# Will this change to a Trainium2 kernel pass its check?

The kernel runs 3 model parts in a row (eva02, sana, gemma270) on the 8 cores of one Trainium2 chip. It is written with Tile and Bass and kept as a source tree under src/, which a build step joins into one file. The check builds it, runs it in the instruction-level simulator with the race detector on, and compares the outputs with a reference. The source before the change passes.

## The change

~~~diff
--- a/src/eva02/hidden.py
+++ b/src/eva02/hidden.py
@@ -42,7 +42,7 @@
         v = open_own(env, part)
     s.hold(s.pe, s.pe.sig(v), ar.pairs[1])
     s.reads(env.rows.tile)
-    spin(nc, s, ar, 0, env.consts.ident, t["h2T"][:].rearrange("p a b -> p (a b)")[:, 0:512], 8, [])
+    spin(nc, s, ar, 0, env.consts.ident, t["h2T"][:].rearrange("p a b -> p (a b)")[:, 0:512], 9, [])
     par = turned(env, s, t, 1, m[1], ready[1], [4, 5], keys, (s.act, s.dve))
     par.pair(0)
     par.pair(1)
--- a/src/eva02/mlp_in.py
+++ b/src/eva02/mlp_in.py
@@ -17,8 +17,12 @@
         out = ar.bank(bank)[:, 0:cols.stop - cols.start]
         env.rows.open(c.ones, out, "e_b_o", cols)
         nc.tensor.matmul(out, c.ident, t["x_own"][:, cols], start=False, stop=False)
-    cache.turn_keys(env, s, t, 0, [4, 5], lanes=(s.act, s.dve))
-    env.stream.lift("mix", s, s.pe, spin(nc, s, ar, 3, c.ident, t["x_own"][:, 0:512], 3, [(s.dve, env.vec_a.ready)]))
+    keys = cache.Keys(env, s, t, 0, [4, 5], lanes=(s.act, s.dve))
+    while keys.left:
+        keys.group()
+        keys.group()
+        n = spin(nc, s, ar, 3, c.ident, t["x_own"][:, 0:512], 3, [(s.dve, env.vec_a.ready)])
+    env.stream.lift("mix", s, s.pe, n)
 def out_projection(env, s, t):
     nc, ar = env.nc, env.arena
     norm = RowNorm(env, s, "e_m", EPS)
--- a/src/eva02/own_norm.py
+++ b/src/eva02/own_norm.py
@@ -7,18 +7,19 @@
 from src.eva02.tables import expand, turn_angles
 def loads(env, s, t, g):
     nc, c = env.nc, env.consts
+    x = lambda q, i: q.dma_start(out=t["x4"][:, i], in_=g("x")[i * 128:i * 128 + 128, :]).then_inc(env.sem(f"x{i}"), 16)
     for i in range(4):
-        nc.sync.dma_start(out=t["x4"][:, i], in_=g("x")[i * 128:i * 128 + 128, :]).then_inc(env.sem(f"x{i}"), 16)
+        x((nc.sync, nc.scalar)[i % 2], i)
+    c.load(nc.scalar)
     nc.scalar.preload_act_table_set("abs_reciprocal_sqrt_and_small")
-    c.load(nc.scalar)
     env.vec_n.load(s, nc.scalar, False)
+    env.stream.pump(s, 1)
     pid = nc.sync.partition_id()
     for i, n in enumerate(("cos", "sin")):
         for part in range(2):
             first = pid % 2 * 512 if part == 0 else 512 - pid % 2 * 512
             src = g(n)[bass.ds(first, 512), :].rearrange("(t p) c -> p t c", p=128)
             nc.sync.dma_start(out=t["angles"][:, i, part * 4:part * 4 + 4], in_=src).then_inc(env.sem(f"angles{i}"), 16)
-    env.stream.pump(s, 1)
     nc.sync.dma_start(out=t["x_own"][:], in_=g("x")[bass.ds(pid // 2 * 128, 128), :]).then_inc(env.sem("x_own"), 16)
     env.vec_a.load(s, nc.sync, True)
     env.rows.load(nc.sync)
~~~

## Review

The change touches own_norm.py, mlp_in.py and hidden.py: load order and queues, key turning with spins, and one spin count. What do the lines of src/eva02/own_norm.py set up for the x loads, their semaphores and the pump?

~~~text
$ cat -n src/eva02/own_norm.py | sed -n '1,80p'
1	import concourse.bass as bass
2	from src.common.linear import accumulate
3	from src.common.norm import RowNorm
4	from src.common.ops import ADD, MULT
5	from src.common.warm import spin
6	from src.eva02.config import EPS, half
7	from src.eva02.tables import expand, turn_angles
8	def loads(env, s, t, g):
9	    nc, c = env.nc, env.consts
10	    for i in range(4):
11	        nc.sync.dma_start(out=t["x4"][:, i], in_=g("x")[i * 128:i * 128 + 128, :]).then_inc(env.sem(f"x{i}"), 16)
12	    nc.scalar.preload_act_table_set("abs_reciprocal_sqrt_and_small")
13	    c.load(nc.scalar)
14	    env.vec_n.load(s, nc.scalar, False)
15	    pid = nc.sync.partition_id()
16	    for i, n in enumerate(("cos", "sin")):
17	        for part in range(2):
18	            first = pid % 2 * 512 if part == 0 else 512 - pid % 2 * 512
19	            src = g(n)[bass.ds(first, 512), :].rearrange("(t p) c -> p t c", p=128)
20	            nc.sync.dma_start(out=t["angles"][:, i, part * 4:part * 4 + 4], in_=src).then_inc(env.sem(f"angles{i}"), 16)
21	    env.stream.pump(s, 1)
22	    nc.sync.dma_start(out=t["x_own"][:], in_=g("x")[bass.ds(pid // 2 * 128, 128), :]).then_inc(env.sem("x_own"), 16)
23	    env.vec_a.load(s, nc.sync, True)
24	    env.rows.load(nc.sync)
25	    env.vec_b.load(s, nc.sync, False)
26	def run(env, s, t, g):
27	    nc, ar, c = env.nc, env.arena, env.consts
28	    loads(env, s, t, g)
29	    c.start(s)
30	    norms, xh_read = {}, {}
31	    def statistics(i):
32	        norms[i] = RowNorm(env, s, ("e_a", "e_a2")[i % 2], EPS)
33	        s.dve.wait_dma(env.sem(f"x{i}"), 16)
34	        for h in range(2):
35	            norms[i].chunk(t["x4"][:, i, half(h)])
36	        norms[i].finish()
37	    def turn(i):
38	        xh = t["xh"][:, i % 2]
39	        if i > 1:
40	            s.dve.wait(s.pe, xh_read[i - 2])
41	        s.pe.wait(*norms[i].apply(xh, t["x4"][:, i]))
42	        for k in range(8):
43	            v = nc.tensor.transpose(ar.bank16(i)[:, k * 128:k * 128 + 128], xh[:, k * 128:k * 128 + 128], c.ident)
44	        xh_read[i] = s.pe.sig(v)
45	        s.act.wait(s.pe, xh_read[i])
46	        a = s.act.sig(nc.scalar.copy(t[f"a{i}"][:].rearrange("p k c -> p (k c)"), ar.bank16(i)))
47	        s.hold(s.act, a, t[f"a{i}"], *([ar.pairs[i // 2]] if i % 2 else []))
48	    s.pool.sig(nc.gpsimd.memset(t["m_row"][:], 0.0))
49	    s.hold(s.pool, s.pool.sig(nc.gpsimd.memset(t["parts"][:], 0.0)), t["parts"])
50	    expand(env, s, t)
51	    statistics(0)
52	    statistics(1)
53	    ready = c.cast(s)
54	    s.pe.wait(s.dve, ready)
55	    warm = lambda n: spin(nc, s, ar, 3, c.ident, c.half[:].rearrange("p a b -> p (a b)"), n, [])
56	    turn(0)
57	    warm(4)
58	    statistics(2)
59	    turn(1)
60	    env.vec_n.transpose(s, c.ident, ready, 7, lane=s.act)
61	    turn_angles(env, s, t, 0)
62	    warm(1)
63	    statistics(3)
64	    turn(2)
65	    s.dve.wait(s.act, env.vec_n.ready)
66	    b16 = s.dve.sig(nc.vector.tensor_copy(t["bias16"][:], env.vec_n.cols[:, 8:16]))
67	    s.pe.wait(s.act, env.vec_n.ready)
68	    n = turn_angles(env, s, t, 1)
69	    turn(3)
70	    s.hold(s.pe, n, ar.pairs[2], ar.pairs[3], t["expand"])
71	    s.hold(s.dve, b16, t["bias16"])
72	    s.uses(t["m_row"], t["x4"], t["xh"], t["x_own"], env.rows.tile, t["angles"])
73	def biases(env, s, t):
74	    nc, ar, v, w = env.nc, env.arena, env.vec_n, env.stream.peek(0)
75	    load, _ = env.stream.take(s)
76	    for i in range(3):
77	        x = accumulate(nc, s, ar.bank(1)[:, i:i + 1], [(w[:, i, k, :], t["bias16"][:, k:k + 1]) for k in range(8)])
78	    p = s.pe.sig(x)
79	    def add():
80	        s.dve.wait(s.pe, p)
~~~

What do the lines of src/eva02/mlp_in.py do around turn_keys, the spin and the lift of mix, and which banks do they hold?

~~~text
$ cat -n src/eva02/mlp_in.py | sed -n '1,80p'
1	from src.common.linear import accumulate
2	from src.common.norm import RowNorm
3	from src.common.turn import Turner
4	from src.common.warm import spin
5	from src.eva02.config import CHUNK, EPS, OUT_PARTS
6	from src.eva02.gate import products
7	from src.gemma270 import cache
8	def open_residual(env, s, t):
9	    nc, ar, c = env.nc, env.arena, env.consts
10	    env.rows.wait(s)
11	    s.pe.wait_dma(env.sem("x_own"), 16)
12	    env.vec_a.transpose(s, c.ident, 0, 3)
13	    env.vec_b.transpose(s, c.ident, 0, 2, lane=s.act)
14	    for cols, bank in OUT_PARTS:
15	        if bank == 2:
16	            s.pe.wait(s.act, env.vec_b.ready)
17	        out = ar.bank(bank)[:, 0:cols.stop - cols.start]
18	        env.rows.open(c.ones, out, "e_b_o", cols)
19	        nc.tensor.matmul(out, c.ident, t["x_own"][:, cols], start=False, stop=False)
20	    cache.turn_keys(env, s, t, 0, [4, 5], lanes=(s.act, s.dve))
21	    env.stream.lift("mix", s, s.pe, spin(nc, s, ar, 3, c.ident, t["x_own"][:, 0:512], 3, [(s.dve, env.vec_a.ready)]))
22	def out_projection(env, s, t):
23	    nc, ar = env.nc, env.arena
24	    norm = RowNorm(env, s, "e_m", EPS)
25	    loads = [env.stream.take(s) for _ in range(3)]
26	    for cols, bank in OUT_PARTS:
27	        out = ar.bank(bank)[:, 0:cols.stop - cols.start]
28	        p = s.pe.sig(accumulate(nc, s, out, [(t["own"][:, k, :], loads[k // 3][1][:, k % 3, cols]) for k in range(8)], opened=True))
29	        norm.chunk(out, (s.pe, p))
30	    for n, _ in loads:
31	        env.stream.give(s, n, p)
32	    norm.finish()
33	    spin(nc, s, ar, 3, env.consts.ident, t["own"][:].rearrange("p a b -> p (a b)")[:, 0:512], 7, [])
34	    return norm
35	def second_norm(env, s, t, norm):
36	    s.act.wait(s.dve, env.vec_a.ready)
37	    s.dve.wait(s.dve, env.vec_a.ready)
38	    nc, ar, xh, v, pair = env.nc, env.arena, t["xh_m"], env.vec_a, env.arena.pairs[0]
39	    q = [norm.apply(xh[:, a:b], pair[:, a:b]) for a, b in ((0, 256), (256, 512), (512, 896))]
40	    q.append(norm.apply(xh[:, 896:1024], ar.bank(2)[:, 0:128]))
41	    tiles = [(xh[:, k * 128:k * 128 + 128], q[(0, 0, 1, 1, 2, 2, 2, 3)[k]], v("e_g_m", k), v("e_b_m", k), t["h2T"][:, k, :]) for k in range(8)]
42	    turner = Turner(nc, s, ar, env.consts.ident, tiles, [3, 6, 7, 3], lanes=(s.act, s.dve))
43	    turner.pair(0)
44	    turner.pair(1)
45	    env.normed = q[3]
46	    return turner
47	def run(env, s, t):
48	    open_residual(env, s, t)
49	    turner = second_norm(env, s, t, out_projection(env, s, t))
50	    loads = {}
51	    products(env, s, t, loads, 0, 2, turner)
52	    s.uses(t["own"], t["x_own"], t["xh_m"], t["b_gu"])
53	    s.reads(env.consts.half, env.vec_a.cols, env.rows.tile)
54	    return loads
~~~

The lines show four x loads on the sync queue, constants on scalar, and mix lifted from a spin on bank 3 after turn_keys with banks 4 and 5. Where are Keys, turn_keys, group, spin, lift, pump and Stream defined and used?

~~~text
$ grep -rnE 'turn_keys|Keys\(|class |def spin|spin\(|def lift|\.lift\(|def pump|\.pump\(|\.group\(|def group|\.left' src
src/sana/layer.py:8:    keys = cache.turn_keys(env, s, t, 2, [5, 6, 7, 4], lanes=(s.act, s.dve))
src/sana/layer.py:43:                env.stream.lift("h2_s", s, s.pe, s.pe.n)
src/sana/layer.py:75:        left = {(0, 5): lambda n: env.stream.lift("part_s", s, s.pe, n)}
src/sana/mlp.py:26:    spin(nc, s, ar, 0, env.consts.ident, t["mixT"][:].rearrange("p a b -> p (a b)")[:, 0:512], 7, [])
src/sana/enter.py:21:    spin(nc, s, ar, 7, env.consts.ident, t["hidT"][:, 0, 0:4, :].rearrange("p a b -> p (a b)"), 6, [])
src/sana/enter.py:95:            env.stream.lift("h_s", s, s.pe, p)
src/sana/attend.py:16:            env.stream.lift("states", s, s.pe, p)
src/common/rowbias.py:9:class RowBias:
src/common/turn.py:2:class Turner:
src/common/norm.py:5:class RowNorm:
src/common/warm.py:1:def spin(nc, s, arena, bank, lhsT, rhs, n, ready):
src/common/outputs.py:2:class Gathered:
src/common/arena.py:9:class Arena:
src/common/stream.py:2:class Load:
src/common/stream.py:5:class Stream:
src/common/stream.py:19:    def lift(self, name, s, lane, count):
src/common/stream.py:21:        self.pump(s, after=(lane, count))
src/common/stream.py:36:    def pump(self, s, upto=None, after=None):
src/common/stream.py:69:        self.pump(s)
src/common/lanes.py:2:class Lane:
src/common/lanes.py:15:class Section:
src/common/lanes.py:40:class Lanes:
src/common/consts.py:10:class Consts:
src/common/vectors.py:2:class Vectors:
src/common/env.py:8:class Env:
src/common/exchange.py:6:class Exchange:
src/gemma270/layer.py:6:        for w in cache.turn_keys(env, s, t, 3, [5, 6, 7, 3], lanes=(s.act, s.dve), reserved=keys):
src/gemma270/layer.py:9:        env.stream.lift("tokens", s, s.dve, h)
src/gemma270/project.py:34:class Value:
src/gemma270/cache.py:9:class Keys:
src/gemma270/cache.py:14:        self.left = [(j, a, min(a + 4, t1)) for j in range(2) for a in range(self.t0, t1, 4)]
src/gemma270/cache.py:18:    def group(self):
src/gemma270/cache.py:20:        (j, a, z), bank, lane = self.left.pop(0), self.banks[self.n % len(self.banks)], self.lanes[self.n % len(self.lanes)]
src/gemma270/cache.py:30:        if not self.left:
src/gemma270/cache.py:34:def turn_keys(env, s, t, i, banks, free=(), lanes=None, reserved=None):
src/gemma270/cache.py:35:    keys = Keys(env, s, t, i, banks, free, lanes, reserved)
src/gemma270/cache.py:36:    while keys.left:
src/gemma270/cache.py:37:        keys.group()
src/build.py:43:class Module:
src/build.py:112:            self.edit(n.lineno, line.index(n.name.encode(), line.index(b"class " if isinstance(n, ast.ClassDef) else b"def ", n.col_offset) + 4), n.name, self.prefix + n.name)
(56 lines in all)
~~~

The grep places Keys at src/gemma270/cache.py:9 and lift and pump at src/common/stream.py:19 and 36. What does Keys.group do per call, what does it do when left is empty, and what differs from turn_keys?

~~~text
$ cat -n src/gemma270/cache.py | sed -n '1,70p'
1	from src.gemma270.loads import KEY_TILES
2	VALUE_PARTS = 6
3	def load_values(env, s, t, b):
4	    src = env.ins["gemma270_v_past"][b, 0].rearrange("(p t) e -> p t e", p=128)
5	    for a in range(0, 17, 6):
6	        tiles = slice(a, min(a + 6, 17))
7	        env.nc.sync.dma_start(out=t["V"][:, b, tiles], in_=src[:, tiles]).then_inc(env.sem("values"), 16)
8	    s.hold(s.pe, max(s.pe.n, 1), t["V"])
9	class Keys:
10	    def __init__(self, env, s, t, i, banks, free=(), lanes=None, reserved=None):
11	        self.env, self.s, self.t, self.banks, self.free, self.lanes = env, s, t, banks, free, lanes or (s.act,)
12	        self.b, self.t0, t1 = KEY_TILES[i]
13	        self.load, self.w = env.stream.take(s, reserved)
14	        self.left = [(j, a, min(a + 4, t1)) for j in range(2) for a in range(self.t0, t1, 4)]
15	        self.read, self.n = {}, 0
16	        self.dst = t[f"KT{self.b}"]
17	        s.uses(self.dst)
18	    def group(self):
19	        nc, ar, s = self.env.nc, self.env.arena, self.s
20	        (j, a, z), bank, lane = self.left.pop(0), self.banks[self.n % len(self.banks)], self.lanes[self.n % len(self.lanes)]
21	        for x in self.read.get(bank, self.free):
22	            s.pe.wait(*x)
23	        for k in range(a, z):
24	            v = nc.tensor.transpose(ar.bank16(bank)[:, (k - a) * 128:(k - a) * 128 + 128], self.w[:, k - self.t0, j * 128:j * 128 + 128], self.env.consts.ident)
25	        p = s.pe.sig(v)
26	        lane.wait(s.pe, p)
27	        dst, src = self.dst[:, j, a * 128:z * 128], ar.bank16(bank)[:, 0:(z - a) * 128]
28	        self.read[bank] = [(lane, lane.sig(nc.scalar.copy(dst, src) if lane is s.act else nc.vector.tensor_copy(dst, src)))]
29	        self.n += 1
30	        if not self.left:
31	            self.env.stream.give(s, self.load, p)
32	    def readers(self):
33	        return [x for r in self.read.values() for x in r]
34	def turn_keys(env, s, t, i, banks, free=(), lanes=None, reserved=None):
35	    keys = Keys(env, s, t, i, banks, free, lanes, reserved)
36	    while keys.left:
37	        keys.group()
38	    return keys.readers()
~~~

Stream.pump and lift are named by the grep at src/common/stream.py:19 to 69. Which queue does pump put its loads on, which arena slots do they take, and what does lift with a PE count wait for?

~~~text
$ cat -n src/common/stream.py | sed -n '1,80p'
1	from src.common.arena import BF16, SLOTS, SLOT
2	class Load:
3	    def __init__(self, shape, parts):
4	        self.shape, self.parts = shape, parts
5	class Stream:
6	    def __init__(self, tc, arena):
7	        self.nc, self.arena = tc.nc, arena
8	        self.filled = [tc.alloc_semaphore(f"filled{i}") for i in range(SLOTS)]
9	        self.level = [0] * SLOTS
10	        self.slots = [arena.place(f"slot{i}", [128, SLOT // 2], BF16, "ring", i * SLOT) for i in range(SLOTS)]
11	        self.fences, self.extras = {}, {}
12	        self.loads, self.issued, self.taken, self.credit, self.target = [], 0, 0, {}, {}
13	    def add(self, loads):
14	        self.loads += loads
15	    def fence(self, name):
16	        self.fences[name] = len(self.loads)
17	    def then(self, name, load):
18	        self.extras[name] = load
19	    def lift(self, name, s, lane, count):
20	        del self.fences[name]
21	        self.pump(s, after=(lane, count))
22	        if name in self.extras:
23	            self.extras[name](s)
24	    def slot(self, n):
25	        return self.slots[n % SLOTS]
26	    def view(self, n):
27	        shape = self.loads[n].shape
28	        size = 1
29	        for d in shape:
30	            size *= d
31	        flat = self.slot(n)[:, 0:size]
32	        if len(shape) == 1:
33	            return flat
34	        names = " ".join("abc"[:len(shape)])
35	        return flat.rearrange(f"p ({names}) -> p {names}", **dict(zip("abc", shape)))
36	    def pump(self, s, upto=None, after=None):
37	        if after:
38	            self.nc.sync.wait_ge(after[0].sem, after[1])
39	        while self.issued < min([upto or len(self.loads), len(self.loads), *self.fences.values()]):
40	            n = self.issued
41	            if n >= SLOTS:
42	                if n - SLOTS not in self.credit:
43	                    return
44	                lane, count = self.credit[n - SLOTS]
45	                if lane is not None:
46	                    self.nc.sync.wait_ge(lane.sem, count)
47	            view = self.view(n)
48	            for pick, src in self.loads[n].parts:
49	                self.nc.sync.dma_start(out=pick(view), in_=src).then_inc(self.filled[n % SLOTS], 16)
50	                self.level[n % SLOTS] += 16
51	            self.target[n] = self.level[n % SLOTS]
52	            s.hold(s.pe, max(s.pe.n, 1), self.slot(n))
53	            self.issued += 1
54	    def peek(self, n):
55	        return self.view(n)
56	    def landed(self, n):
57	        return self.filled[n % SLOTS], self.target[n]
58	    def reserve(self):
59	        self.taken += 1
60	        return self.taken - 1
61	    def take(self, s, n=None):
62	        n = self.reserve() if n is None else n
63	        s.pe.wait_dma(self.filled[n % SLOTS], self.target[n])
64	        s.late.append((self.slot(n), lambda: n in self.credit))
65	        return n, self.view(n)
66	    def give(self, s, n, count):
67	        self.credit[n] = (s.pe, count)
68	        s.hold(s.pe, count, self.slot(n))
69	        self.pump(s)
70	    def settle(self):
71	        self.credit = {n: (None, 0) for n in self.credit}
72	def by_rows(src, k0, k1, pick=lambda v: v, cols=None, step=1):
73	    src = src[:, :] if cols is None else src[:, cols]
74	    out = []
75	    for k in range(k0, k1, step):
76	        n = min(step, k1 - k)
77	        part = src[k * 128:(k + n) * 128, :].rearrange("(k p) c -> p k c", k=n)
78	        out.append((lambda v, a=k - k0, b=k - k0 + n: pick(v)[:, a:b], part))
79	    return out
~~~

The lines of stream.py show that pump waits on nothing for the first SLOTS loads unless after is given. The grep places spin at src/common/warm.py:1. What does spin write, where does it wait on its ready list, and what does it return for one and for several calls?

~~~text
$ cat -n src/common/warm.py | sed -n '1,40p'
1	def spin(nc, s, arena, bank, lhsT, rhs, n, ready):
2	    for w in ready:
3	        s.pe.wait(*w)
4	    width = rhs.shape[-1]
5	    for _ in range(n):
6	        v = nc.tensor.matmul(arena.bank(bank)[:, 0:width], lhsT, rhs, start=True, stop=True)
7	    return s.pe.sig(v)
~~~

The lines gave Keys.left as two halves j, so the group count is even for any range, and spin signals once. The grep names class Vectors at src/common/vectors.py:2. Which queue and semaphore does load use for vec_n, vec_a and vec_b, what does its third argument do, and what does transpose wait for?

~~~text
$ cat -n src/common/vectors.py | sed -n '1,60p'
1	from src.common.ops import BF16, F32
2	class Vectors:
3	    def __init__(self, tc, arena, name, at, entries, overlap=False):
4	        self.nc, self.arena, self.entries, self.overlap, self.col, n = tc.nc, arena, entries, overlap, {}, 0
5	        for key, vec in entries:
6	            self.col[key] = n
7	            n += -(-vec.shape[0] // 128)
8	        self.n = n
9	        self.rows = arena.place(name + "_rows", [128, 128], BF16, "consts", at + 512)
10	        self.cols = arena.place(name + "_cols", [128, 128], F32, "consts", at)
11	        self.landed, self.total = tc.alloc_semaphore(name), 0
12	    def load(self, s, queue, clear):
13	        if clear:
14	            queue.wait_ge(s.dve.sem, s.dve.sig(self.nc.vector.memset(self.rows[:], 0.0)))
15	        s.uses(self.rows)
16	        for key, vec in self.entries:
17	            at, full = self.col[key], vec.shape[0] // 128
18	            if full:
19	                queue.dma_start(out=self.rows[at:at + full, :], in_=vec[0:full * 128].rearrange("(k p) -> k p", p=128)).then_inc(self.landed, 16)
20	                self.total += 16
21	            if vec.shape[0] % 128 and self.overlap:
22	                queue.dma_start(out=self.rows[at + full:at + full + 1, :], in_=vec[vec.shape[0] - 128:].unsqueeze(0)).then_inc(self.landed, 16)
23	                self.total += 16
24	            elif vec.shape[0] % 128:
25	                queue.dma_start(out=self.rows[at + full:at + full + 1, 0:vec.shape[0] % 128], in_=vec[full * 128:].unsqueeze(0)).then_inc(self.landed, 16)
26	                self.total += 16
27	    def transpose(self, s, ident, ready, bank, lane=None):
28	        lane = lane or s.dve
29	        s.pe.wait_dma(self.landed, self.total)
30	        s.pe.wait(s.dve, ready)
31	        ps = self.arena.bank16(bank)[:, 0:self.n]
32	        n = s.pe.sig(self.nc.tensor.transpose(ps, self.rows[0:self.n, :], ident[0:self.n, 0:self.n]))
33	        lane.wait(s.pe, n)
34	        self.ready = lane.sig(self.nc.scalar.copy(self.cols[:, 0:self.n], ps) if lane is s.act else self.nc.vector.tensor_copy(self.cols[:, 0:self.n], ps))
35	        s.hold(lane, self.ready, self.rows, self.cols)
36	        return self.ready
37	    def __call__(self, key, k=0):
38	        return self.cols[:, self.col[key] + k:self.col[key] + k + 1]
~~~

What do the lines of src/eva02/hidden.py hold, read and wait for around the spin on bank 0 and the turned calls?

~~~text
$ cat -n src/eva02/hidden.py | sed -n '1,80p'
1	from src.common.ops import ADD, FN, MULT, SUB
2	from src.common.turn import Turner
3	from src.common.warm import spin
4	from src.eva02.config import EPS, HIDDEN_TILES, PARTS, half, width
5	from src.gemma270 import cache
6	def scalars(env, s, t):
7	    nc, m = env.nc, (env.norms["e_h"], env.norms["e_p"])
8	    s.dve.sig(nc.vector.tensor_copy(t["stat_all"][:, 0], t["stat"][:]))
9	    n = s.dve.sig(nc.vector.tensor_copy(t["stat_all"][:, 1], t["stat_par"][:]))
10	    s.dve.wait(s.dve, n)
11	    flat, ready = t["stat_all"][:].rearrange("p a b c -> p (a b) c"), []
12	    for i in (1, 0):
13	        src = flat[:, 1:3] if i else flat[:, 0:4:3]
14	        n = s.dve.sig(nc.vector.bn_aggr(out=m[i]["mv"][:], in_=src))
15	        s.act.wait(s.dve, n)
16	        ready.append(s.act.sig(nc.scalar.activation(out=m[i]["rs"][:], in_=m[i]["mv"][:, 1:2], func=FN.Abs_reciprocal_sqrt, bias=env.consts.eps[EPS], scale=1.0)))
17	    s.uses(*(x for y in m for x in (y["mv"], y["rs"])), t["stat_all"], t["stat_par"], t["stat"])
18	    s.reads(env.consts.small)
19	    return m, ready[::-1]
20	def turned(env, s, t, tile, m, ready, banks, free, lanes):
21	    nc, v, hid, h = env.nc, env.vec_a, t["hid"][:, tile], []
22	    s.dve.wait(s.act, ready)
23	    for a, b in ((0, 256), (256, 768), (768, 1344)):
24	        n = s.dve.sig(nc.vector.tensor_scalar(out=hid[:, a:b], in0=hid[:, a:b], scalar1=m["mv"][:, 0:1], scalar2=m["rs"][:], op0=SUB, op1=MULT))
25	        h += [(s.dve, n)] * ((b - a + 127) // 128)
26	    tiles = []
27	    for k in range(HIDDEN_TILES):
28	        w = width(k)
29	        tiles.append((hid[:, k * 128:k * 128 + w], h[k], v("e_g_hid", k)[0:w], v("e_b_hid", k)[0:w], t["hidT"][0:w, tile, k, :]))
30	    return Turner(nc, s, env.arena, env.consts.ident, tiles, banks, free, lanes)
31	def product(env, s, t, tile, k, cols, w, bank, first):
32	    p, n = width(k), cols.stop - cols.start
33	    return env.nc.tensor.matmul(env.arena.bank(bank)[:, 0:n], t["hidT"][0:p, tile, k, :], w[0:p, k % 3, cols], start=first and k == 0, stop=k == 10)
34	def open_own(env, part):
35	    cols, bank = part
36	    return env.rows.open(env.consts.ones, env.arena.bank(bank)[:, 0:cols.stop - cols.start], "e_b_down", cols)
37	def down_partner(env, s, t):
38	    nc, ar = env.nc, env.arena
39	    keys = cache.turn_keys(env, s, t, 1, [4, 5, 6, 7], lanes=(s.act, s.dve))
40	    m, ready = scalars(env, s, t)
41	    for part in PARTS[0:2]:
42	        v = open_own(env, part)
43	    s.hold(s.pe, s.pe.sig(v), ar.pairs[1])
44	    s.reads(env.rows.tile)
45	    spin(nc, s, ar, 0, env.consts.ident, t["h2T"][:].rearrange("p a b -> p (a b)")[:, 0:512], 8, [])
46	    par = turned(env, s, t, 1, m[1], ready[1], [4, 5], keys, (s.act, s.dve))
47	    par.pair(0)
48	    par.pair(1)
49	    spin(nc, s, ar, 0, env.consts.ident, t["h2T"][:].rearrange("p a b -> p (a b)")[:, 0:512], 2, [])
50	    own = turned(env, s, t, 0, m[0], ready[0], [6, 7], keys, (s.act, s.dve))
51	    loads, last = [], {}
52	    for k in range(HIDDEN_TILES):
53	        if k % 3 == 0:
54	            loads.append(env.stream.take(s))
55	            if k == 0:
56	                env.stream.lift("stats", s, s.pe, s.pe.n)
57	        s.pe.wait(*par.got[k])
58	        for ch in range(2):
59	            v = product(env, s, t, 1, k, half(ch), loads[-1][1], ch, True)
60	            if k == 10:
61	                last[ch] = s.pe.sig(v)
62	        if k in (0, 2, 4, 6):
63	            par.pair(k // 2 + 2)
64	        elif k < 10:
65	            own.pair({1: 0, 3: 1, 5: 2, 7: 3, 8: 4, 9: 5}[k])
66	    s.act.wait(s.pe, last[0])
67	    s.hold(s.act, s.act.sig(nc.scalar.copy(t["part_out"][:, 0:512], ar.bank(0))), t["part_out"], ar.pairs[0])
68	    s.dve.wait(s.pe, last[1])
69	    s.hold(s.dve, s.dve.sig(nc.vector.tensor_copy(t["part_out"][:, 512:1024], ar.bank(1))), t["part_out"], ar.pairs[0])
70	    s.hold_all(par.got[-3:], ar.pairs[2])
71	    s.hold_all(own.got[-3:], ar.pairs[3], t["hidT"])
72	    s.hold(s.pe, last[1], t["hid"], t["h2T"])
73	    s.reads(env.consts.half, env.vec_a.cols)
74	    return loads
75	def down_own(env, s, t, loads):
76	    last = []
77	    open_own(env, PARTS[2])
78	    for cols, bank in PARTS:
79	        for k in range(HIDDEN_TILES):
80	            v = product(env, s, t, 0, k, cols, loads[k // 3][1], bank, False)
~~~

The grep named class Env at src/common/env.py:8. Does env.sem give each name its own semaphore?

~~~text
$ cat -n src/common/env.py | sed -n '1,80p'
1	from src.common.consts import Consts
2	from src.common.lanes import Lanes
3	from src.common.norm import scratch
4	from src.common.rowbias import RowBias
5	from src.common.stream import Stream
6	from src.common.vectors import Vectors
7	NORMS = ("e_a", "e_a2", "e_m", "e_h", "e_p", "s_a", "s_m")
8	class Env:
9	    def __init__(self, tc, arena, ins):
10	        self.tc, self.arena, self.ins, self.nc = tc, arena, ins, tc.nc
11	        self.lanes, self.stream, self.consts = Lanes(tc), Stream(tc, arena), Consts(tc, arena)
12	        e, s, g = (lambda n: ins["eva02_" + n]), (lambda n: ins["sana_" + n]), (lambda n: ins["gemma270_" + n])
13	        self.vec_n = Vectors(tc, arena, "vec_n", 3392, [("e_" + n, e(n)) for n in ("g_a", "b_a", "b_q", "b_k", "b_v")])
14	        self.vec_a = Vectors(tc, arena, "vec_a", 1856, [("e_" + n, e(n)) for n in ("g_m", "b_m", "g_hid", "b_hid")]
15	                             + [("g_" + n, g(n)) for n in ("g_a", "g_a2", "g_m", "g_m2", "g_qn", "g_kn")] + [("g_" + n, g(n)[0, :]) for n in ("cos", "sin")])
16	        self.vec_b = Vectors(tc, arena, "vec_b", 2624, [("s_" + n, s(n)) for n in ("g_a", "b_a", "g_m", "b_m", "b_q", "b_mup")], overlap=True)
17	        self.rows = RowBias(tc, arena, "rows", "rows", 0, 2176, [
18	            ("e_b_gate", 0, 0, e("b_gate")), ("e_b_up", 32, 0, e("b_up")), ("e_b_o", 64, 0, e("b_o")), ("s_b_o", 64, 1024, s("b_o")), ("e_b_down", 96, 0, e("b_down"))])
19	        self.normed, self.kv, self.spread = None, None, {}
20	        self.sems, self.norms = {}, {n: scratch(arena, n, 4160 + 256 * i) for i, n in enumerate(NORMS)}
21	    def sem(self, name):
22	        if name not in self.sems:
23	            self.sems[name] = self.tc.alloc_semaphore(name)
24	        return self.sems[name]
~~~

The statistics step waits for its x semaphore on the DVE lane, while RowNorm in src/common/norm.py is where x4 is read. Which engines read x4 in chunk and apply, and after which waits?

~~~text
$ cat -n src/common/norm.py | sed -n '1,60p'
1	from src.common.ops import F32, FN, MULT, SUB
2	def scratch(arena, name, at):
3	    p = lambda n, w, o: arena.place(f"{name}_{n}", [128, w], F32, "consts", at + o)
4	    return {"st": p("st", 36, 0), "mv": p("mv", 2, 160), "rs": p("rs", 1, 192)}
5	class RowNorm:
6	    def __init__(self, env, s, site, eps):
7	        self.site = site
8	        self.nc, self.s, self.m, self.eps, self.n = env.tc.nc, s, env.norms[site], env.consts.eps[eps], 0
9	        s.uses(*self.m.values())
10	        s.reads(env.consts.small)
11	    def chunk(self, src, *ready):
12	        i, self.n = self.n, self.n + 1
13	        for w in ready:
14	            self.s.dve.wait(*w)
15	        if i == 0 and self.s.norm_read.get(self.site):
16	            self.s.dve.wait(*self.s.norm_read[self.site])
17	        self.last = self.s.dve.sig(self.nc.vector.bn_stats(out=self.m["st"][:, 6 * i:6 * i + 6], in_=src))
18	        return self.last
19	    def finish(self):
20	        nc, s, m = self.nc, self.s, self.m
21	        s.dve.wait(s.dve, self.last)
22	        a = s.dve.sig(nc.vector.bn_aggr(out=m["mv"][:], in_=m["st"][:, 0:6 * self.n]))
23	        s.act.wait(s.dve, a)
24	        self.ready = s.act.sig(nc.scalar.activation(out=m["rs"][:], in_=m["mv"][:, 1:2], func=FN.Abs_reciprocal_sqrt, bias=self.eps, scale=1.0))
25	    def apply(self, out, src):
26	        s, m = self.s, self.m
27	        s.dve.wait(s.act, self.ready)
28	        s.norm_read[self.site] = (s.act, self.ready)
29	        return s.dve, s.dve.sig(self.nc.vector.tensor_scalar(out=out, in0=src, scalar1=m["mv"][:, 0:1], scalar2=m["rs"][:, 0:1], op0=SUB, op1=MULT))
~~~

No second wait on x4 exists in norm.py: bn_stats and apply both run on DVE, after x semaphores awaited there; env.sem gives one semaphore per name. KEY_TILES and the key sources lie in src/gemma270/loads.py. How many loads does keys return for each index?

~~~text
$ cat -n src/gemma270/loads.py | sed -n '1,30p'
1	from src.common.stream import Load, by_rows
2	KEY_TILES = ((0, 0, 9), (0, 9, 17), (1, 0, 9), (1, 9, 17))
3	def keys(g, i):
4	    b, t0, t1 = KEY_TILES[i]
5	    return [Load((t1 - t0, 256), [(lambda v: v, g("k_past")[b, 0].rearrange("(p t) e -> p t e", p=128)[:, t0:t1, :])])]
6	def weights(g):
7	    out = [Load((n, 1024), by_rows(g("w_q"), k, k + n)) for k, n in ((0, 3), (3, 2))]
8	    out.append(Load((2, 5, 256), [x for i, n in enumerate(("w_k", "w_v")) for x in by_rows(g(n), 0, 5, lambda v, i=i: v[:, i], step=5)]))
9	    out += [Load((n, 640), by_rows(g("w_o"), k, k + n, step=2)) for k, n in ((0, 5), (5, 3))]
10	    out.append(Load((2, 5, 256), [x for i, n in enumerate(("w_gate", "w_up")) for x in by_rows(g(n), 0, 5, lambda v, i=i: v[:, i], step=5)]))
11	    out.append(Load((2, 640), by_rows(g("w_down"), 0, 2, step=2)))
12	    return out
~~~

Groups come to six for KEY_TILES[0], banks 4 and 5. For the moved pump: what awaits slot 0 in src/eva02/own_norm.py after line 73?

~~~text
$ cat -n src/eva02/own_norm.py | sed -n '73,110p'
73	def biases(env, s, t):
74	    nc, ar, v, w = env.nc, env.arena, env.vec_n, env.stream.peek(0)
75	    load, _ = env.stream.take(s)
76	    for i in range(3):
77	        x = accumulate(nc, s, ar.bank(1)[:, i:i + 1], [(w[:, i, k, :], t["bias16"][:, k:k + 1]) for k in range(8)])
78	    p = s.pe.sig(x)
79	    def add():
80	        s.dve.wait(s.pe, p)
81	        n = s.dve.sig(nc.vector.tensor_tensor(out=t["bias"][:], in0=ar.bank(1)[:, 0:3], in1=v.cols[:, 16:19], op=ADD))
82	        s.act.wait(s.dve, n)
83	        return n
84	    return load, p, add
85	def gains(env, s, t, bias):
86	    w, (load, p, add) = env.stream.peek(0), bias
87	    s.dve.wait_dma(*env.stream.landed(0))
88	    counts = {}
89	    for which in (slice(0, 2), slice(2, 3)):
90	        for k in range(8):
91	            n = s.dve.sig(env.nc.vector.tensor_scalar(out=t["w_gain"][:, which, k, :], in0=w[:, which, k, :], scalar1=env.vec_n.cols[:, k:k + 1], scalar2=None, op0=MULT))
92	            counts.update({(i, k): n for i in range(which.start, which.stop)})
93	        if which.start == 0:
94	            added = add()
95	    env.stream.give(s, load, p)
96	    s.hold(s.dve, n, env.stream.slot(load))
97	    s.reads(env.vec_n.cols)
98	    return counts, added
~~~

The tail of own_norm.py shows PE waiting for slot 0 through take and DVE through landed(0). Does the changed kernel pass the build, the race detector and the comparison?

## Verdict

1. The change splits the x4 loads over sync and scalar, moves the tables load ahead of the preload and pump ahead of the angles, spreads spins between key groups, and lengthens one spin in hidden.py.
2. x4: own_norm.py line 33 makes DVE wait for 16 on x{i}; env.sem keys semaphores by name, and norm.py lines 17 and 29 read x4 on DVE. Queue order guarded nothing there.
3. pump(s, 1) waits on nothing for load 0 (stream.py lines 38 to 46); slot 0 is awaited at own_norm.py lines 75 and 87.
4. KEY_TILES[0] has 9 tiles, so 3 groups for each of 2 halves: 6 groups, three rounds of two, no pop from an empty list. Lanes and banks alternate as before.
5. Bank 3: the first spin waits for vec_a.ready, whose DVE copy is issued before the key copies, so no cycle forms. Later spins share PE order.
6. mix is lifted on the last spin's count, behind all groups, as before; give stays within the fence.
7. The ninth spin in hidden.py stays ahead of the bank 0 products on PE, and h2T is held to last[1]. Likely outcome: it passes.

Forecast: passes.

## The check

~~~text
tile_stack_eva02_sana_gemma270.py: 48 modules, 2100 lines
Relative error of output 0 in the simulator: 4.927e-03
Relative error of output 1 in the simulator: 4.370e-03
Relative error of output 2 in the simulator: 5.750e-03
1 passed
~~~

## What the pass rests on

The changed kernel passed with output errors of 4.927e-03, 4.370e-03 and 5.750e-03, which does not show why. Does the DVE wait in the looped spin of src/eva02/mlp_in.py, now ahead of key groups three to six, carry the order on bank 3?

env.vec_a.transpose in open_residual writes bank 3 on PE and DVE copies it to cols. In the old code key groups four and six waited for DVE copies signalled after that copy (three and five waited for ACT copies), so the spin's own wait was covered. The first looped spin now follows two groups, which wait on no reader because free is empty; PE has waited for ACT through vec_b.ready, not for this DVE copy. Without the wait on vec_a.ready the spin matmul overwrites bank 3 with nothing ordering it after the DVE read, so the race detector should report a RaceCondition.

~~~diff
--- a/src/eva02/mlp_in.py
+++ b/src/eva02/mlp_in.py
@@ -21,7 +21,7 @@
     while keys.left:
         keys.group()
         keys.group()
-        n = spin(nc, s, ar, 3, c.ident, t["x_own"][:, 0:512], 3, [(s.dve, env.vec_a.ready)])
+        n = spin(nc, s, ar, 3, c.ident, t["x_own"][:, 0:512], 3, [])
     env.stream.lift("mix", s, s.pe, n)
 def out_projection(env, s, t):
     nc, ar = env.nc, env.arena
~~~

The build should succeed and the run should stop with a RaceCondition on pair1: a PE matmul of the first looped spin writes bank 3 while the DVE copy of the vec_a transpose reads it unordered.

~~~text
tile_stack_eva02_sana_gemma270.py: 48 modules, 2100 lines
E   concourse.bass_interp.WorkerRaceCondition: Worker process crashed during simulation: 1 (exit code 1), 2 (exit code 1), 3 (exit code 1), 4 (exit code 1), 5 (exit code 1), 6 (exit code 1), 7 (exit code 1), 8 (exit code 1)
E   Worker 1 raised bass_rust.PsumBankConflict: PSUM bank conflict (core 0): PE WRITE(pair1) and the earlier DVE READ(pair1) both use PSUM bank 3, partitions 0-31, and nothing orders them: the earlier instruction is DVE instruction #74 and engine PE is only synchronized with DVE instructions through #71. Two engines may not access one 2048-byte PSUM bank within the same 32-partition quadrant at the same time, reads included and whether or not their bytes overlap (here partitions 0-127 on DVE and 0-127 on PE): the bank is one single-ported RAM per partition and the hardware does not arbitrate. On trn2 the NEFF runs to completion and NRT reports TRAINIUM_NC_ERROR_TYPE_PSUM_COLLISION (NRT_EXEC_COMPLETED_WITH_ERR, code 1004), a colliding read can return corrupted data and a colliding Activation or DVE write is mostly dropped; measured for every pairing of a PE write, an Activation read or write and a DVE read or write in one block, clean across quadrants and across banks. Order the two with a semaphore wait, or put them on different banks. (neuron-cc's scheduler fences such pairs, in a p
E   Prior Instruction I-3701 : DVE TensorCopy wait:S[act1]>=31 out=[dt.float32@timed_kernel/vec_a_cols_115_set:[[128, 128], [1, 64]]] in=[dt.bfloat16@pair1_set+1024:[[2048, 128], [1, 64]]]  update:S[dve0]++1 layer=timed_kernel
E   Current Instruction I-3726 :  PE Matmult out=[dt.float32@pair1_set+512:[[1024, 128], [1, 512]]] in=[dt.bfloat16@timed_kernel/x_own_150_set:[[1024, 128], [1, 512]], dt.bfloat16@timed_kernel/tables_b_109_set:[[384, 128], [1, 128]]] start_tensor_calc=True stop_tensor_calc=True tile_size=(128, 128) tile_position=(0, 0)  layer=timed_kernel
E   Prior READ AP: PhysicalAccessPattern(ap=[[2048, 128], [1, 64]], offset=1024, dtype=dt.bfloat16, dynamic_ap_info=None, memref='pair1', memsetref='pair1_set', shape_register=None, bass_ap=None)
E   Current WRITE AP: PhysicalAccessPattern(ap=[[1024, 128], [1, 512]], offset=512, dtype=dt.float32, dynamic_ap_info=None, memref='pair1', memsetref='pair1_set', shape_register=None, bass_ap=None)
E   Prior Instruction Traceback:
E     File "test_sim_stack_eva02_sana_gemma270.py", line 1161, in test_tile_stack_eva02_sana_gemma270
E       _rtest()
E     File "test_sim_stack_eva02_sana_gemma270.py", line 867, in test_tile_stack_eva02_sana_gemma270
E       _ret = tile_stack_eva02_sana_gemma270_kernel(tc, ins, outs)
E     File "src/main.py:17, in tile_stack_eva02_sana_gemma270_kernel
E       schedule__run(common_env__Env(tc, common_arena__Arena(tc.nc, ctx), ins), outs)
E     File "src/schedule.py:47, in schedule__run
E       sana_layer__enter_section(env, t, ex, eva02_layer__run(env, t, ex))
E     File "src/eva02/layer.py:12, in eva02_layer__run
E       loads = eva02_mlp_in__run(env, s, t)
E     File "src/eva02/mlp_in.py:52, in eva02_mlp_in__run
E       eva02_mlp_in__open_residual(env, s, t)
E     File "src/eva02/mlp_in.py:12, in eva02_mlp_in__open_residual
E       env.vec_a.transpose(s, c.ident, 0, 3)
E     File "src/common/vectors.py:34, in transpose
E       self.ready = lane.sig(self.nc.scalar.copy(self.cols[:, 0:self.n], ps) if lane is s.act else self.nc.vector.tensor_copy(self.cols[:, 0:self.n], ps))
E   Current Instruction Traceback:
E     File "test_sim_stack_eva02_sana_gemma270.py", line 1161, in test_tile_stack_eva02_sana_gemma270
E       _rtest()
E     File "test_sim_stack_eva02_sana_gemma270.py", line 867, in test_tile_stack_eva02_sana_gemma270
E       _ret = tile_stack_eva02_sana_gemma270_kernel(tc, ins, outs)
E     File "src/main.py:17, in tile_stack_eva02_sana_gemma270_kernel
E       schedule__run(common_env__Env(tc, common_arena__Arena(tc.nc, ctx), ins), outs)
E     File "src/schedule.py:47, in schedule__run
E       sana_layer__enter_section(env, t, ex, eva02_layer__run(env, t, ex))
E     File "src/eva02/layer.py:12, in eva02_layer__run
E       loads = eva02_mlp_in__run(env, s, t)
E     File "src/eva02/mlp_in.py:52, in eva02_mlp_in__run
E       eva02_mlp_in__open_residual(env, s, t)
E     File "src/eva02/mlp_in.py:24, in eva02_mlp_in__open_residual
E       n = common_warm__spin(nc, s, ar, 3, c.ident, t["x_own"][:, 0:512], 3, [])
E     File "src/common/warm.py:6, in common_warm__spin
E       v = nc.tensor.matmul(arena.bank(bank)[:, 0:width], lhsT, rhs, start=True, stop=True)
E   (The other workers' errors are in this exception's `raised`, and on stderr.)
1 failed
~~~

## Why

In src/eva02/mlp_in.py, vec_a.transpose writes to bank 3 on PE and a DVE copy reads it. The first looped spin writes bank 3 after two key groups, which wait on no reader because free is empty; its wait on vec_a.ready orders that write behind the copy. With this wait taken out, the run ended in WorkerRaceCondition, worker 1 raising PsumBankConflict on this matmul and this copy. No run isolates the split x4 loads, the moved tables load and pump, or the ninth spin matmul in hidden.py.

The source before the change and the changed kernel, where PE waited for vec_a.ready or a later DVE copy before the spin wrote bank 3, passed; the version whose first spin had neither wait ahead of it failed.

Read before the verdict: src/eva02/own_norm.py:1-80, src/eva02/mlp_in.py:1-80, src/gemma270/cache.py:1-70, src/common/stream.py:1-80, src/common/warm.py:1-40, src/common/vectors.py:1-60, src/eva02/hidden.py:1-80, src/common/env.py:1-80, src/common/norm.py:1-60, src/gemma270/loads.py:1-30, src/eva02/own_norm.py:73-110.
